# Will this change to a Trainium2 kernel pass its check?

The kernel runs 3 model parts in a row (loftr, wavlm, wan) on the 8 cores of one Trainium2 chip. It is written with Tile and Bass and kept as a source tree under src/, which a build step joins into one file. The check builds it, runs it in the instruction-level simulator with the race detector on, and compares the outputs with a reference. The source before the change passes.

## The change

~~~diff
--- a/src/common/matmul.py
+++ b/src/common/matmul.py
@@ -13,7 +13,7 @@
                 wait(t, k)
             ins = nc.tensor.matmul(
                 bank[:, t * n : (t + 1) * n],
-                lhsT=w[:, k, (first + t) * 128 : (first + t + 1) * 128],
+                lhsT=(w(k) if callable(w) else w[:, k, :])[:, (first + t) * 128 : (first + t + 1) * 128],
                 rhs=x(k) if callable(x) else x[:, k, :],
                 start=False,
                 stop=last and k == ks[-1],
--- a/src/common/norms.py
+++ b/src/common/norms.py
@@ -26,11 +26,21 @@
     h.act.then(h.nc.scalar.activation(out, x, ACT.Ln, bias=eps, scale=scale))
     return h.act.up(h.nc.scalar.activation(out, out, ACT.Exp, bias=factor, scale=-0.5))
 def gain_and_bias(h, *, x, out, gain, bias, kt, chunks=()):
-    h.dve.wait(h.dve, h.dve.n)
+    nc, act, dve = h.nc, h.act, h.dve
+    have = dve.n
+    act.wait(dve, have)
+    dve.wait(dve, have)
     for k in range(kt):
         dst = chunks[k // 3][:, k % 3, :] if chunks else out[:, k, :]
-        ins = h.nc.vector.tensor_scalar(dst, x[:, k, :], gain[:, k : k + 1], bias[:, k : k + 1], ALU.mult, ALU.add)
+        g, b = gain[:, k : k + 1], bias[:, k : k + 1]
+        if k % 3 == 2:
+            act.up(nc.scalar.activation(dst, x[:, k, :], ACT.Identity, bias=b, scale=g))
+        else:
+            ins = nc.vector.tensor_scalar(dst, x[:, k, :], g, b, ALU.mult, ALU.add)
+        if k % 3 == 1:
+            dve.up(ins)
         if chunks and k % 3 == 2:
-            h.dve.holds(chunks[k // 3], at=h.dve.up(ins))
-    return h.dve.n if chunks else h.dve.up(ins)
+            dve.holds(chunks[k // 3], at=dve.n)
+            act.holds(chunks[k // 3], at=act.n)
+    return [(dve, dve.n), (act, act.n)]
 
--- /dev/null
+++ b/src/common/warm.py
@@ -0,0 +1,6 @@
+def warm(h, k, bank, count):
+    rhs = k["ident"][:, :].unsqueeze(1).to_broadcast([128, 4, 128])
+    for _ in range(count):
+        ins = h.nc.tensor.matmul(bank[:, :], lhsT=k["ident"][:, :], rhs=rhs, start=True, stop=True)
+    return h.pe.up(ins)
+
--- a/src/loftr/attend.py
+++ b/src/loftr/attend.py
@@ -2,8 +2,9 @@
 from src.loftr.config import HEADS, KT, N, NA, PAIRS
 ALU, ACT = mybir.AluOpType, mybir.ActivationFunctionType
 BF16 = mybir.dt.bfloat16
-def inside(h, k, t):
+def inside(h, k, t, q):
     nc, pe, dve = h.nc, h.pe, h.dve
+    pe.wait(dve, q)
     mask = k["causal"][:, :].unsqueeze(1).to_broadcast([N, 6, N])
     for part in range(2):
         bank = h.bank[4 + part]
--- a/src/loftr/close.py
+++ b/src/loftr/close.py
@@ -21,7 +21,8 @@
     return norms.gain_and_bias(h, x=t["l_n"], out=t["l_h"], gain=k["vecs"][:, G_M : G_M + KT], bias=k["vecs"][:, B_M : B_M + KT], kt=KT)
 def feed_forward(h, k, t, have):
     nc, pe, act, dve = h.nc, h.pe, h.act, h.dve
-    pe.wait(dve, have)
+    for lane, count in have:
+        pe.wait(lane, count)
     hid = []
     for part in range(2):
         bank = h.bank[6 + part]
--- a/src/loftr/front.py
+++ b/src/loftr/front.py
@@ -61,33 +61,34 @@
         x = e[rows, :].rearrange("p (k n) -> p k n", **shape)
         ins = nc.vector.scalar_tensor_tensor(out, z, 1.0, x, ALU.add, ALU.max)
     return dve.up(ins)
-def project(h, s, k, t, have):
+def _weights(h, s, name):
+    def wait(tile, kk):
+        if tile == 0 and kk in (0, KT // 2):
+            h.pe.wait(*s.at["l", name, kk // (KT // 2)])
+    return wait
+def keys_values(h, s, k, t, have):
     nc, pe, act, dve = h.nc, h.pe, h.act, h.dve
     hT = t["l_h"]
-    pe.wait(dve, have)
+    for lane, count in have:
+        pe.wait(lane, count)
     pe.wait(s.small, s.small.n)
-    def weights(name):
-        def wait(tile, kk):
-            if tile == 0 and kk in (0, KT // 2):
-                pe.wait(*s.at["l", name, kk // (KT // 2)])
-        return wait
     matmul.bias_cols(nc, h.bank[3][:, 0:480], t["l_bias"][0:6, 1, :], k["pick80"], 6, N)
-    keys = pe.up(matmul.weight_cols(nc, h.bank[3], t["l_wk"], hT, range(KT), 6, N, wait=weights("k")))
-    ins = matmul.token_rows(nc, h.bank[4:6], hT, t["l_wv"], t["l_bv"], k["ones"], KT, N, 384, wait=weights("v"))
-    vals = pe.up(ins)
-    matmul.bias_cols(nc, h.bank[6][:, 0:480], t["l_bias"][0:6, 0, :], k["pick80"], 6, N)
-    qs = pe.up(matmul.weight_cols(nc, h.bank[6], t["l_wq"], hT, range(KT), 6, N, wait=weights("q")))
+    keys = pe.up(matmul.weight_cols(nc, h.bank[3], t["l_wk"], hT, range(KT), 6, N, wait=_weights(h, s, "k")))
+    vals = pe.up(matmul.token_rows(nc, h.bank[4:6], hT, t["l_wv"], t["l_bv"], k["ones"], KT, N, 384, wait=_weights(h, s, "v")))
     kT = feature_map(h, h.bank[3], keys, t["l_e1"], [(slice(0, 128), t["l_kT"][:, :, :])])
     act.wait(pe, vals)
     for part in range(2):
         src = h.bank[4 + part][0:N, 0:384].rearrange("p (a b) -> p a b", b=64)
         ins = nc.scalar.copy(t["l_v1"][:, part * 6 : part * 6 + 6, 0:64], src)
-    v1 = act.up(ins)
-    qbd = feature_map(
+    return kT, act.up(ins)
+def queries(h, k, t):
+    nc, pe = h.nc, h.pe
+    matmul.bias_cols(nc, h.bank[6][:, 0:480], t["l_bias"][0:6, 0, :], k["pick80"], 6, N)
+    qs = pe.up(matmul.weight_cols(nc, h.bank[6], t["l_wq"], t["l_h"], range(KT), 6, N))
+    return feature_map(
         h, h.bank[6], qs, t["l_e2"],
         [(slice(0, 64), t["l_qbd"][0:64, :, 0, :]), (slice(64, 128), t["l_qbd"][64:128, :, 1, :])],
     )
-    return kT, v1, qbd
 def states(h, k, t, kT, v1):
     nc, pe, act, dve = h.nc, h.pe, h.act, h.dve
     pe.wait(dve, kT)
--- a/src/loftr/layer.py
+++ b/src/loftr/layer.py
@@ -1,4 +1,5 @@
 from src.common import consts, vectors
+from src.common.warm import warm
 from src.common.lanes import GELU, LN_EXP
 from src.loftr import attend, close, front
 def _names(t, *names):
@@ -24,24 +25,28 @@
         h.pe.wait(h.pool, picks)
         h.act.wait(h.pool, zeroed)
         h.dve.wait(h.pool, zeroed)
-        kT, v1, qbd = front.project(h, s, k, t, have)
+        kT, v1 = front.keys_values(h, s, k, t, have)
         front.states(h, k, t, kT, v1)
-        h.pe.holds(*_names(t, "xrow", "kT", "knat", "v1", "h", "wk", "wv", "wq", "bias", "bv", "vrows"), *h.bank)
+        used = [*h.bank[0:6], h.bank[7]]
+        h.pe.holds(*_names(t, "xrow", "kT", "knat", "v1", "h", "wk", "wv", "bias", "bv", "vrows"), *used)
         h.pe.holds(*(k[n] for n in ("ident", "ones", "pick80")))
-        h.dve.holds(*_names(t, "xT", "c", "sq", "rs", "n", "h", "kT", "e1", "e2", "qbd", "v1", "send"), *h.bank)
+        h.dve.holds(*_names(t, "xT", "c", "sq", "rs", "n", "h", "kT", "e1", "v1", "send"), *used)
         h.dve.holds(*(k[n] for n in ("ident", "ones", "vecs")))
-        h.act.holds(*_names(t, "c", "sq", "e1", "e2", "v1", "knat", "send"), *h.bank)
-        h.pool.holds(*(k[n] for n in ("flip", "swap", "causal", "pick80", "pick64", "earlier", "every", "percore", "cols", "table", "eye")))
+        h.act.holds(*_names(t, "c", "sq", "e1", "v1", "knat", "send", "n", "h"), k["vecs"], *used)
+        h.pool.holds(t["l_qbd"], *(k[n] for n in ("flip", "swap", "causal", "pick80", "pick64", "earlier", "every", "percore", "cols", "table", "eye")))
 def inside(h, k, t):
     with h.section("loftr_inside"):
-        attend.inside(h, k, t)
-        vectors.turn(h, k["vecs"], t["l_vrows"], 12, 24, k["ident"], h.bank[6])
-        h.pe.holds(*_names(t, "kT", "qbd", "vrows"), k["ident"], *h.bank[4:7])
-        h.dve.holds(t["l_sm"], k["causal"], k["vecs"], *h.bank[4:7])
+        attend.inside(h, k, t, front.queries(h, k, t))
+        vectors.turn(h, k["vecs"], t["l_vrows"], 12, 24, k["ident"], h.bank[7])
+        warm(h, k, h.bank[7], 4)
+        h.pe.holds(*_names(t, "kT", "qbd", "vrows", "wq", "h", "bias"), k["ident"], k["pick80"], *h.bank[4:8])
+        h.act.holds(t["l_e2"])
+        h.dve.holds(*_names(t, "sm", "e2", "qbd"), k["causal"], k["vecs"], *h.bank[4:8])
 def prefix(h, k, t):
     with h.section("loftr_prefix"):
         attend.before(h, k, t)
-        h.pe.holds(t["l_got"], k["earlier"], k["every"], *h.bank[0:2])
+        warm(h, k, h.bank[7], 10)
+        h.pe.holds(t["l_got"], k["earlier"], k["every"], k["ident"], *h.bank[0:2], h.bank[7])
         h.act.holds(t["l_pre"], h.bank[0])
         h.dve.holds(t["l_pre"], h.bank[1])
 def closing(h, k, t):
@@ -54,7 +59,7 @@
         h.pe.holds(*_names(t, "sm", "v1", "qbd", "pab", "mix", "mixT", "x1b", "sq", "h", "hid", "wo", "wup", "wdown", "bias"), *h.bank)
         h.pe.holds(*(k[n] for n in ("ident", "ones", "pick80")))
         h.dve.holds(*_names(t, "rs", "mix", "x1", "xT", "c", "sq", "n", "h", "y"), k["vecs"], *h.bank)
-        h.act.holds(*_names(t, "mixT", "x1", "x1b", "c", "sq", "hid"), *h.bank)
+        h.act.holds(*_names(t, "mixT", "x1", "x1b", "c", "sq", "hid", "n", "h"), k["vecs"], *h.bank)
 def rows_out(h, k, t):
     with h.section("loftr_rows"):
         close.token_major(h, k, t)
--- a/src/schedule.py
+++ b/src/schedule.py
@@ -35,12 +35,14 @@
     wavlm.zeros(h, k, w)
     exchange.scatter(tc, (l["l_got"][:, :], l["l_send"][:, :]), pattern=exchange.ROWS)
     loftr.inside(h, k, l)
+    with h.section("small_wavlm", [s.late]):
+        wavlm_loads.small_loads(h, s.late, nc.scalar, k, w, ins)
     loftr.prefix(h, k, l)
     exchange.scatter(tc, (l["l_pab"][:, :], l["l_pre"][:, :]), pattern=exchange.ROWS)
-    with s.block(h, "stream_wavlm", gate=l["l_pab"], small=s.late):
+    with h.section("small_wan", [s.late]):
+        wan_loads.vector_rows(h, s.late, nc.scalar, k["rows2"], ins)
+    with s.block(h, "stream_wavlm", gate=l["l_pab"]):
         loftr_front.later_loads(s, l, ins, ("mdown",))
-        wavlm_loads.small_loads(h, s.late, nc.sync, k, w, ins)
-        wan_loads.vector_rows(h, s.late, nc.sync, k["rows2"], ins)
         wavlm_loads.loads(s, w, ins)
         wan_loads.slot_columns(h, s, n, ins)
     loftr.closing(h, k, l)
@@ -49,47 +51,50 @@
     wavlm.project(h, s, k, w, l["l_y"], l["l_y"][:, :, 0:NA])
     exchange.gather(tc, (flat(w["w_kg"]), flat3(w["w_ks"])), (w["w_vg"][:, :, :], w["w_vs"][:, :]))
     loftr.rows_out(h, k, l)
+    wan.keep_warm(h, k, 14)
+    wavlm.attention(h, s, k, w, l["l_y"], l["l_y"][:, :, 0:NA])
     with s.block(h, "stream_mod", gate=w["w_vg"], small=s.late):
+        wan_loads.mem_rows(s, n, ins)
         wavlm_loads.ffn_loads(s, w, ins)
         wan_loads.mod_columns(s, n, ins, 0)
         wan_loads.mod_columns(s, n, ins, 1)
         wan_loads.late_small(h, s.late, nc.sync, n, ins)
-    wavlm.attention(h, s, k, w, l["l_y"], l["l_y"][:, :, 0:NA])
     exchange.gather(tc, *((flat(w[f"w_xg{c}"]), flat3(w[f"w_nb{c}"])) for c in range(2)))
+    wan.mem_columns(h, k, n)
     wan.modulation(h, k, n)
     exchange.gather(tc, (n["n_modg"][:, :].rearrange("p (r c) -> p r c", r=8), n["n_msend"][:, :]))
     exchange.quiet_gather(tc, y0_all[:, :, :], l["l_ynat"][:, :], "R p f -> S R p f", w["w_xg1"][:, :, :, :])
     with s.block(h, "stream_cross", gate=w["w_xg1"]):
         wan_loads.cross_columns(s, n, ins)
+        wan_loads.square(s, n, ins, "cq", range(0, 1))
     wavlm.feed_forward(h, k, w)
     exchange.scatter(tc, *((flat(w[f"w_parts{c}"]), flat(w[f"w_part{c}"])) for c in range(2)))
     wan.spread(h, k, n)
-    wan.fold(h, n, range(0, 4))
-    wan.mem_columns(h, k, n)
+    wan.fold(h, n, range(0, 6))
+    wan.cross_project(h, k, n)
     with s.block(h, "stream_o", gate=w["w_parts1"]):
-        wan_loads.square(s, n, ins, "cq", range(0, 3))
+        wan_loads.square(s, n, ins, "cq", range(1, 4))
     wavlm.finish(h, k, w)
+    exchange.quiet_gather(
+        tc, n["n_kv2g"][:, :, :, :, :].rearrange("p t a r c -> p (t a) r c"), flat(n["n_kvs2"], "p t a c -> p (t a) c"),
+        "R p j c -> S p j R c", w["w_parts1"][:, :, :, :])
     wan.input_norm(h, k, n, w)
     exchange.gather(tc, (flat(n["n_ng"]), flat3(n["n_wn"])))
-    wan.fold(h, n, range(4, 6))
-    wan.cross_project(h, k, n)
-    with s.block(h, "stream_cq", gate=n["n_ng"], small=s.late):
-        wan_loads.rope_rows(h, s.late, nc.sync, n, ins)
-        wan_loads.square(s, n, ins, "cq", range(3, 4))
-        wan_loads.square(s, n, ins, "o", range(0, 2))
+    with s.block(h, "stream_cq", gate=n["n_ng"]):
+        wan_loads.square(s, n, ins, "o", range(0, 3))
+    wan.rope_tables(h, k, n)
+    wan.keep_warm(h, k, 8)
     wan.queries_keys(h, k, n)
     exchange.gather(tc, (n["n_sg"][:, :], n["n_srow"][:, :]), pattern="R p f -> S (R p) f")
-    exchange.quiet_gather(
-        tc, n["n_kv2g"][:, :, :, :, :].rearrange("p t a r c -> p (t a) r c"), flat(n["n_kvs2"], "p t a c -> p (t a) c"),
-        "R p j c -> S p j R c", n["n_sg"][:, :])
-    wan.rope_tables(h, k, n)
     wan.values_rope(h, k, n)
+    wan.keep_warm(h, k, 6, bank=5)
     with s.block(h, "stream_co", gate=n["n_sg"]):
-        wan_loads.square(s, n, ins, "o", range(2, 4))
+        wan_loads.square(s, n, ins, "o", range(3, 4))
         wan_loads.square(s, n, ins, "co", range(0, 2))
     wan.self_attention(h, k, n)
     exchange.scatter(tc, (flat(n["n_recv"]), flat(n["n_send"])))
     wan.cross_keys(h, k, n)
+    wan.keep_warm(h, k, 8)
     wan.zeros(h, n)
     wavlm.rows_out(h, k, w)
     with s.block(h, "stream_last", gate=n["n_recv"]):
@@ -99,6 +104,7 @@
         wan_loads.feed_forward(s, n, ins)
     exchange.gather(tc, *((flat(n[f"n_hg{c}"]), flat3(n[f"n_h3{c}"])) for c in range(4)))
     exchange.quiet_gather(tc, y1_all[:, :, :], w["w_ynat"][:, :], "R p f -> S R p f", n["n_hg3"][:, :, :, :])
+    wan.keep_warm(h, k, 10)
     wan.feed_forward(h, k, n)
     exchange.scatter(tc, *((flat(n[f"n_parts{c}"]), flat(n[f"n_part{c}"])) for c in range(4)))
     y0 = outs[0]
--- a/src/wan/layer.py
+++ b/src/wan/layer.py
@@ -1,5 +1,6 @@
 from src.common import ffn
 from src.common.lanes import GELU, LN_EXP
+from src.common.warm import warm
 from src.wan import close, crosskv, mod, qkv, rope, selfatt, tokens
 from src.wan.config import B_UP, KA, KB, KT, QA, QB, UP_ROWS, UP_TILES
 def _names(t, *ns):
@@ -15,6 +16,10 @@
         mod.columns(h, k, t, h.bank[7])
         h.pe.holds(*_names(t, "wmod", "sc"), h.bank[7])
         h.dve.holds(t["n_msend"], k["vecs2"], h.bank[7])
+def keep_warm(h, k, count, bank=7):
+    with h.section("warm"):
+        warm(h, k, h.bank[bank], count)
+        h.pe.holds(k["ident"], h.bank[bank])
 def mem_columns(h, k, t):
     with h.section("wan_mem"):
         crosskv.turn_mem(h, k, t, h.bank[0:3])
@@ -41,6 +46,7 @@
 def fold(h, t, rows):
     with h.section("wan_fold"):
         mod.fold(h, t, rows)
+        h.act.holds(*_names(t, "raw", "mods", "junk32"))
         h.dve.holds(*_names(t, "raw", "mods", "wf", "junk32"))
 def rope_tables(h, k, t):
     with h.section("wan_tables"):
@@ -62,12 +68,16 @@
         h.dve.holds(*_names(t, "kq", "bslot"), k["vecs2"], *h.bank[0:6])
 def values_rope(h, k, t):
     with h.section("wan_rope"):
+        done = []
+        for i, slot in enumerate((KA, KB, QA, QB)):
+            done.append(rope.rotate(
+                h, k, t, at=qkv.AT[slot], n=qkv.WIDTH[slot], bank=h.bank[i], buffer=i % 2, free=done[i - 2] if i > 1 else 0,
+                table=512 if slot == QB else 0))
         qkv.values(h, t)
-        for i, slot in enumerate((KA, KB, QA, QB)):
-            rope.rotate(h, k, t, at=qkv.AT[slot], n=qkv.WIDTH[slot], bank=h.bank[i], have=0, table=512 if slot == QB else 0)
         h.pe.holds(*_names(t, "ng", "wf", "kq"), k["swap"], *h.bank[0:4], *h.bank[6:8])
         h.act.holds(t["n_v"], *h.bank[6:8])
-        h.dve.holds(*_names(t, "v", "kq", "cs", "t1", "t2", "rot"), *h.bank[0:4], *h.bank[6:8])
+        h.pool.holds(*_names(t, "kq", "cs", "t1"))
+        h.dve.holds(*_names(t, "v", "cs", "t1", "t2", "rot"), *h.bank[0:4], *h.bank[6:8])
 def self_attention(h, k, t):
     with h.section("wan_selfatt"):
         keys, rq = selfatt.scales(h, k, t)
@@ -87,9 +97,9 @@
         x3b = tokens.cross_output(h, k, t, cmix)
         tokens.second_norm(h, k, t, x3b)
         h.table(GELU)
-        h.pe.holds(*_names(t, "mixB", "bias", "x2b", "sq", "q2p", "k2T", "p2", "pT2", "kv2g", "cmix", "wco", "x3b"))
+        h.pe.holds(*_names(t, "mixB", "bias", "x2b", "sq", "q2p", "k2T", "p2", "pT2", "kv2g", "cmix", "wco0", "wco1", "wco2", "wco3", "x3b"))
         h.pe.holds(k["pick64"], k["ones"], k["ident"], *h.bank)
-        h.act.holds(*_names(t, "x2", "x2b", "sq", "rs", "p2", "neg", "tot", "pT2", "cmix", "x3", "x3b", "c"), *h.bank)
+        h.act.holds(*_names(t, "x2", "x2b", "sq", "rs", "p2", "neg", "tot", "pT2", "cmix", "x3", "x3b", "c", "n", "mods"), *h.bank)
         h.dve.holds(*_names(t, "mixB", "x2", "mods", "q2p", "rs", "neg", "tot", "p2", "pT2", "cmix", "x3", "c", "n"), w["w_y"], *h.bank)
 def feed_forward(h, k, t):
     with h.section("wan_ffn"):
--- a/src/wan/loads.py
+++ b/src/wan/loads.py
@@ -4,6 +4,7 @@
 def slots(me):
     return (me // 2) * 3 + (me % 2) * 2, (me // 2) * 3 + 1
 def vector_rows(h, lane, engine, rows, ins):
+    lane.holds(rows)
     def up(dst, src):
         lane.up(engine.dma_start(out=dst, in_=src), 16)
     def lines(name):
@@ -20,8 +21,9 @@
     up(rows[G_CQ : G_CQ + 12, :], lines("g_cqn"))
     up(rows[G_CK : G_CK + 12, :], lines("g_ckn"))
     up(rows[B_UP : B_UP + 5, 0:112], ins["wan_b_up"].rearrange("(n p) -> n p", p=112))
+def mem_rows(s, t, ins):
+    s.halves(("n", "mem"), t["n_mem"], ins["wan_mem"], parts=1)
 def cross_columns(s, t, ins):
-    s.halves(("n", "mem"), t["n_mem"], ins["wan_mem"], parts=1)
     for i, name in enumerate(("w_ck", "w_cv")):
         s.load(t["n_wckv"][:, :, i * 192 : i * 192 + 192], weight_view(ins["wan_" + name]), t["n_wckv"])
 def mod_columns(s, t, ins, part):
@@ -35,9 +37,8 @@
         s.load(t["n_raw"][:, :, i, :], weight_view(ins["wan_" + name])[:, :, bass.ds(first * 128, 256)], t["n_raw"])
 def square(s, t, ins, name, parts):
     src = weight_view(ins["wan_w_" + name])
-    for i in parts:
-        rows = slice(3 * i, 3 * i + 3)
-        s.load(t["n_w" + name][:, rows, :], src[:, rows, :], t["n_w" + name])
+    for q in parts:
+        s.load(t[f"n_w{name}{q}"][:, :, :], src[:, 3 * q : 3 * q + 3, :], t[f"n_w{name}{q}"])
 def feed_forward(s, t, ins):
     s.load(t["n_wup"][:, :, :], weight_view(ins["wan_w_up"]), t["n_wup"])
     s.load(t["n_wdown"][:, :, :], ins["wan_w_down"].rearrange("(k p) n -> p k n", p=112), t["n_wdown"])
@@ -46,12 +47,10 @@
         lane.up(engine.dma_start(out=t["n_bias"][:, i, :], in_=ins["wan_" + name].rearrange("(n p) -> n p", p=128)), 16)
     for i, name in enumerate(("b_ck", "b_cv")):
         lane.up(engine.dma_start(out=t["n_bckv"][0:1, i * 192 : i * 192 + 192], in_=ins["wan_" + name].unsqueeze(0)), 16)
-    lane.holds(t["n_bias"], t["n_bckv"])
-def rope_rows(h, lane, engine, t, ins):
     half = h.me(engine) % 2
     for i, name in enumerate(("cos", "sin")):
         src = ins["wan_" + name].rearrange("(a p) d -> p a d", p=128)
         lane.up(engine.dma_start(out=t["n_csn"][:, i * 6 : i * 6 + 4, :], in_=src), 16)
         lane.up(engine.dma_start(out=t["n_csn"][:, i * 6 + 4 : i * 6 + 6, :], in_=src[:, bass.ds(half * 2, 2), :]), 16)
-    lane.holds(t["n_csn"])
+    lane.holds(t["n_bias"], t["n_bckv"], t["n_csn"])
 
--- a/src/wan/mod.py
+++ b/src/wan/mod.py
@@ -49,15 +49,20 @@
     dve.then(ins)
     return dve.up(nc.vector.tensor_tensor(t["n_bslot"][:, 0:6], t["n_bslot"][:, 0:6], k["vecs2"][:, B_SLOT : B_SLOT + 6], ALU.add))
 def fold(h, t, rows):
-    nc, dve = h.nc, h.dve
-    half = h.me(nc.vector) % 2
+    nc, act, dve = h.nc, h.act, h.dve
     wf = t["n_wf"][:, :, :, :].rearrange("p k (a e) c -> p k a e c", e=2)
+    halves = [h.me(e) % 2 for e in (nc.scalar, nc.vector)]
+    done = []
     for kk in rows:
         for slot in range(2):
-            at = half * 128 if slot == 0 else (1 - half) * 128
-            top, low = (t["n_raw"][:, i, :, bass.ds(at, 128)] for i in (kk, 6 + kk))
+            at = [x * 128 if slot == 0 else (1 - x) * 128 for x in halves]
+            low = t["n_raw"][:, 6 + kk, :, bass.ds(at[0], 128)]
+            top = t["n_raw"][:, kk, :, bass.ds(at[1], 128)]
             tmp = t["n_junk32"][:, slot, :, :]
-            dve.then(nc.vector.tensor_scalar(tmp, low, t["n_mods"][:, SCALE1 + 6 + kk : SCALE1 + 7 + kk], None, ALU.mult))
-            dve.then(nc.vector.scalar_tensor_tensor(
-                wf[:, kk, :, slot, :], top, t["n_mods"][:, SCALE1 + kk : SCALE1 + kk + 1], tmp, ALU.mult, ALU.add))
+            if len(done) > 1:
+                act.wait(dve, done[-2])
+            have = act.up(nc.scalar.activation(tmp, low, ACT.Copy, scale=t["n_mods"][:, SCALE1 + 6 + kk : SCALE1 + 7 + kk]))
+            dve.wait(act, have)
+            done.append(dve.up(nc.vector.scalar_tensor_tensor(
+                wf[:, kk, :, slot, :], top, t["n_mods"][:, SCALE1 + kk : SCALE1 + kk + 1], tmp, ALU.mult, ALU.add)))
 
--- a/src/wan/plan.py
+++ b/src/wan/plan.py
@@ -1,9 +1,9 @@
 from src.common.arena import BF16, F32
 ROWS = [
     ("n_wmod", [128, 12, 1152], BF16, "W1", 36864),
-    ("n_wo", [128, 12, 1536], BF16, "W1", 0),
-    ("n_wcq", [128, 12, 1536], BF16, "W1", 36864),
-    ("n_wco", [128, 12, 1536], BF16, "W2", 0),
+    *((f"n_wo{q}", [128, 3, 1536], BF16, "W1", 9216 * q) for q in range(4)),
+    *((f"n_wcq{q}", [128, 3, 1536], BF16, "W1", 36864 + 9216 * q) for q in range(4)),
+    *((f"n_wco{q}", [128, 3, 1536], BF16, "W2", 9216 * q) for q in range(4)),
     ("n_wup", [128, 12, 560], BF16, "W1", 0),
     ("n_wdown", [112, 5, 1536], BF16, "W1", 13440),
     *((f"n_hg{c}", [128, 8, 3, 64], BF16, "W1", 36864 + 3072 * c) for c in range(4)),
@@ -32,14 +32,14 @@
     ("n_bckv", [1, 384], BF16, "CK", 8544),
     ("n_wn", [128, 6, 64], BF16, "AC", 29888),
     ("n_ng", [128, 8, 6, 64], BF16, "W2", 18432),
-    ("n_csn", [128, 12, 64], BF16, "AC", 35264),
+    ("n_csn", [128, 12, 64], BF16, "W1", 64512),
     ("n_dup", [128, 12, 128], BF16, "W2", 24576),
     ("n_cs", [128, 2, 768], BF16, "WM", 24576),
     ("n_kq", [128, 1792], BF16, "WM", 0),
     ("n_rot", [128, 1792], BF16, "WM", 3584),
     ("n_sqr", [128, 2, 512], BF16, "WM", 7168),
-    ("n_t1", [128, 512], BF16, "WM", 9216),
-    ("n_t2", [128, 512], BF16, "WM", 10240),
+    ("n_t1", [128, 2, 512], BF16, "WM", 9216),
+    ("n_t2", [128, 2, 512], BF16, "AC", 33472),
     ("n_rk", [128, 512], F32, "WM", 11264),
     ("n_p", [128, 3, 512], BF16, "WM", 13312),
     ("n_v", [128, 4, 256], BF16, "WM", 16384),
--- a/src/wan/rope.py
+++ b/src/wan/rope.py
@@ -14,15 +14,17 @@
         lane, copy = (act, nc.scalar.copy) if b else (dve, nc.vector.tensor_copy)
         lane.wait(pe, turned)
         lane.up(copy(t["n_cs"][:, b, :], view))
-def rotate(h, k, t, *, at, n, bank, have, table=0):
-    nc, pe, dve = h.nc, h.pe, h.dve
+def rotate(h, k, t, *, at, n, bank, buffer, free, table=0):
+    nc, pe, dve, pool = h.nc, h.pe, h.dve, h.pool
     x = t["n_kq"][:, at : at + n]
-    pe.wait(dve, have)
     done = pe.up(nc.tensor.matmul(bank[:, 0:n], lhsT=k["swap"][:, :], rhs=x, start=True, stop=True))
     cos, sin = (t["n_cs"][:, i, table : table + n] for i in (0, 1))
-    dve.wait(dve, dve.n)
-    nc.vector.tensor_tensor(t["n_t1"][:, 0:n], x, cos, ALU.mult)
+    t1, t2 = (t[name][:, buffer, 0:n] for name in ("n_t1", "n_t2"))
+    pool.wait(dve, free)
+    first = pool.up(nc.gpsimd.tensor_tensor(t1, x, cos, ALU.mult))
     dve.wait(pe, done)
-    dve.then(nc.vector.tensor_tensor(t["n_t2"][:, 0:n], bank[:, 0:n], sin, ALU.mult))
-    return dve.up(nc.vector.tensor_tensor(t["n_rot"][:, at : at + n], t["n_t1"][:, 0:n], t["n_t2"][:, 0:n], ALU.add))
+    dve.wait(dve, free)
+    dve.then(nc.vector.tensor_tensor(t2, bank[:, 0:n], sin, ALU.mult))
+    dve.wait(pool, first)
+    return dve.up(nc.vector.tensor_tensor(t["n_rot"][:, at : at + n], t1, t2, ALU.add))
 
--- a/src/wan/tokens.py
+++ b/src/wan/tokens.py
@@ -5,6 +5,8 @@
 ALU, ACT = mybir.AluOpType, mybir.ActivationFunctionType
 def tiles(bank, n=N):
     return bank[:, 0 : 6 * n].rearrange("p (k n) -> p k n", n=n)
+def quarters(t, name):
+    return lambda k: t[f"n_w{name}{k // 3}"][:, k % 3, :]
 def gated(h, t, *, banks, done, gate, base, out):
     nc, dve = h.nc, h.dve
     counts = []
@@ -26,9 +28,9 @@
         j, i = divmod(head, 3)
         return t["n_mixB"][:, j, :] if i == 1 else recv[:, 2 * j + i // 2, 0, :]
     done = matmul.square(
-        h, banks=h.bank[2:4], w=t["n_wo"], x=mix, bias=t["n_bias"][:, 0, :], pick=k["pick64"],
+        h, banks=h.bank[2:4], w=quarters(t, "o"), x=mix, bias=t["n_bias"][:, 0, :], pick=k["pick64"],
         ready=[lambda: pe.wait(dve, mixB), lambda: None])
-    pe.holds(t["n_wo"], t["n_recv"], at=done[1])
+    pe.holds(*(t[f"n_wo{q}"] for q in range(4)), t["n_recv"], at=done[1])
     x2 = gated(h, t, banks=h.bank[2:4], done=done, gate=GATE1, base=lambda b: y, out="n_x2")
     counts = []
     for b in range(2):
@@ -39,9 +41,9 @@
     nc, pe, act, dve = h.nc, h.pe, h.act, h.dve
     banks = h.bank[5:7]
     done = matmul.square(
-        h, banks=banks, w=t["n_wcq"], x=t["n_x2b"], bias=t["n_bias"][:, 1, :], pick=k["pick64"],
+        h, banks=banks, w=quarters(t, "cq"), x=t["n_x2b"], bias=t["n_bias"][:, 1, :], pick=k["pick64"],
         ready=halves(lambda c: pe.wait(act, c), x2b))
-    pe.holds(t["n_wcq"], at=done[1])
+    pe.holds(*(t[f"n_wcq{q}"] for q in range(4)), at=done[1])
     total = h.bank[7][:, 0:N]
     for b, bank in enumerate(banks):
         act.wait(pe, done[b])
@@ -91,7 +93,7 @@
 def cross_output(h, k, t, cmix):
     nc, pe, act, dve = h.nc, h.pe, h.act, h.dve
     done = matmul.square(
-        h, banks=h.bank[2:4], w=t["n_wco"], x=t["n_cmix"], bias=t["n_bias"][:, 2, :], pick=k["pick64"],
+        h, banks=h.bank[2:4], w=quarters(t, "co"), x=t["n_cmix"], bias=t["n_bias"][:, 2, :], pick=k["pick64"],
         ready=halves(lambda c: pe.wait(*c), cmix))
     x3b = []
     for b in range(2):
--- a/src/wavlm/attend.py
+++ b/src/wavlm/attend.py
@@ -5,10 +5,10 @@
 def window_attention(h, s, k, t):
     nc, pe, act, dve = h.nc, h.pe, h.act, h.dve
     first = (h.me(nc.tensor) // 4) * 4
-    window = h.me(nc.scalar) // 4
+    window = h.me(nc.sync) // 4
     vg = t["w_vg"][:, :, :].rearrange("p (w a b) f -> p w a b f", w=2, a=2)
     for b in range(2):
-        s.v.up(nc.scalar.dma_start(out=t["w_vn"][b * 64 : b * 64 + 64, :, :], in_=vg[:, window, :, b, :]), 16)
+        s.v.up(nc.sync.dma_start(out=t["w_vn"][b * 64 : b * 64 + 64, :, :], in_=vg[:, window, :, b, :]), 16)
     s.v.holds(t["w_vn"], t["w_vg"])
     def score(pair, out):
         nc.tensor.matmul(out, lhsT=k["flip"][:, :], rhs=t["w_pos"][:, pair, :], start=True, stop=False, skip_group_check=True)
--- a/src/wavlm/close.py
+++ b/src/wavlm/close.py
@@ -22,7 +22,8 @@
     act.wait(dve, x1)
     x1b = act.up(nc.scalar.copy(t["w_x1b"][:, :, :], t["w_x1"][:, :, :]))
     have = _norm(h, k, t, "w_x1", "w_x1b", x1b, G_A, B_A, "w_n")
-    act.wait(dve, have)
+    act.wait(*have[0])
+    act.wait(*have[1])
     for c in range(2):
         act.holds(t[f"w_nb{c}"], at=act.up(nc.scalar.copy(t[f"w_nb{c}"][:, :, :], t["w_n"][:, 3 * c : 3 * c + 3, :])))
 def finish(h, k, t):
--- a/src/wavlm/layer.py
+++ b/src/wavlm/layer.py
@@ -29,7 +29,7 @@
         h.table(GELU)
         h.pe.holds(*_names(t, "kg", "qbd", "pos", "p", "vn", "pT", "mixT", "wo", "bias", "x1b", "sq"), *used)
         h.pe.holds(*(k[n] for n in ("ident", "flip", "pick64", "ones")))
-        h.act.holds(*_names(t, "p", "pT", "neg", "sum", "mixT", "x1", "x1b", "c", "sq", "rs", "n"), *used)
+        h.act.holds(*_names(t, "p", "pT", "neg", "sum", "mixT", "x1", "x1b", "c", "sq", "rs", "n"), k["vecs2"], *used)
         h.dve.holds(*_names(t, "p", "pT", "neg", "sum", "vn", "mixT", "x1", "c", "rs", "n"), src, k["vecs2"], *used)
 def feed_forward(h, k, t):
     with h.section("wavlm_ffn"):
@@ -47,7 +47,7 @@
         close.finish(h, k, t)
         h.pe.holds(*_names(t, "parts0", "parts1", "bias", "x2b", "sq"), k["pick64"], k["ident"], k["ones"], *used)
         h.dve.holds(*_names(t, "x2", "n", "c", "rs", "y"), k["vecs2"], *used)
-        h.act.holds(*_names(t, "x2", "x2b", "c", "sq", "rs"), *used)
+        h.act.holds(*_names(t, "x2", "x2b", "c", "sq", "rs", "y"), k["vecs2"], *used)
 def rows_out(h, k, t):
     with h.section("wavlm_rows"):
         close.token_major(h, k, t)
~~~

## Review

The change moves norms onto two lanes, adds warm matmuls, reorders src/schedule.py and moves n_csn and n_t2. How do the lanes count, wait and hold tiles, and what does a section do with them?

~~~text
$ cat -n src/common/lanes.py | sed -n '1,49p'
1	from contextlib import contextmanager
2	LN_EXP, GELU = "natural_log_exp_and_others", "gelu_apprx_tanh_and_others"
3	class Lane:
4	    def __init__(self, tc, engine, name):
5	        self.e, self.sem, self.n, self.held = engine, tc.alloc_semaphore(name), 0, []
6	    def up(self, ins, by=1):
7	        ins.then_inc(self.sem, by)
8	        self.n += by
9	        return self.n
10	    def then(self, ins):
11	        self.wait(self, self.up(ins))
12	        return self.n
13	    def wait(self, lane, count):
14	        if count:
15	            self.e.wait_ge(lane.sem, count)
16	    def holds(self, *tensors, at=None):
17	        self.held.append((at, [t[:] for t in tensors]))
18	class Hands:
19	    def __init__(self, tc):
20	        self.tc, self.nc = tc, tc.nc
21	        nc = tc.nc
22	        self.pe, self.act, self.dve, self.pool = (
23	            Lane(tc, e, n) for e, n in ((nc.tensor, "pe"), (nc.scalar, "act"), (nc.vector, "dve"), (nc.gpsimd, "pool"))
24	        )
25	        self.sp = Lane(tc, nc.sync, "sp")
26	        self.lanes = [self.pe, self.act, self.dve, self.pool, self.sp]
27	        self._me = {}
28	        self.bank = [nc.alloc_psum_tensor(f"bank{i}", [128, 512]) for i in range(8)]
29	    def me(self, engine):
30	        key = str(engine.engine)
31	        if key not in self._me:
32	            self._me[key] = engine.partition_id()
33	        return self._me[key]
34	    def table(self, name):
35	        self.nc.scalar.preload_act_table_set(name)
36	    @contextmanager
37	    def section(self, name, extra=()):
38	        done = {}
39	        lanes = [*self.lanes, *extra]
40	        for lane in lanes:
41	            lane.n, lane.held = 0, []
42	        with self.tc.tile_critical(name=name, done=done):
43	            yield
44	            for lane in lanes:
45	                assert lane.n or not lane.held, f"{name}: {lane.sem} holds tensors but never counts"
46	                if lane.n:
47	                    done[(lane.sem, lane.n)] = []
48	                for at, tensors in lane.held:
49	                    done.setdefault((lane.sem, at or lane.n), []).extend(tensors)
~~~

The counts of the lanes in self.lanes and extra restart at zero in every section, and lines 45 to 49 hand each lane's last count and held tensors to the tile_critical of the section. How does src/wan/plan.py place n_csn, n_t2 and the square weights, and which tiles share their regions?

~~~text
$ cat -n src/wan/plan.py | sed -n '1,72p'
1	from src.common.arena import BF16, F32
2	ROWS = [
3	    ("n_wmod", [128, 12, 1152], BF16, "W1", 36864),
4	    ("n_wo", [128, 12, 1536], BF16, "W1", 0),
5	    ("n_wcq", [128, 12, 1536], BF16, "W1", 36864),
6	    ("n_wco", [128, 12, 1536], BF16, "W2", 0),
7	    ("n_wup", [128, 12, 560], BF16, "W1", 0),
8	    ("n_wdown", [112, 5, 1536], BF16, "W1", 13440),
9	    *((f"n_hg{c}", [128, 8, 3, 64], BF16, "W1", 36864 + 3072 * c) for c in range(4)),
10	    *((f"n_part{c}", [128, 8, 3, 64], BF16, "W1", 49152 + 3072 * c) for c in range(4)),
11	    *((f"n_parts{c}", [128, 8, 3, 64], BF16, "W1", 61440 + 3072 * c) for c in range(4)),
12	    ("n_raw", [128, 12, 3, 256], BF16, "WM", 0),
13	    ("n_wckv", [128, 12, 384], BF16, "WM", 18432),
14	    ("n_wf", [128, 6, 6, 128], BF16, "WF", 0),
15	    ("n_mem", [128, 2, 1536], BF16, "W1", 18432),
16	    ("n_memT", [128, 12, 256], BF16, "W1", 24576),
17	    ("n_junk", [128, 1536], BF16, "W2", 27648),
18	    ("n_junk32", [128, 2, 3, 128], F32, "W2", 30720),
19	    ("n_kvs2", [128, 2, 2, 192], BF16, "AC", 23744),
20	    ("n_kv2g", [128, 2, 2, 8, 192], BF16, "AC", 0),
21	    ("n_k2T", [128, 12, 256], BF16, "AC", 12288),
22	    ("n_modg", [128, 72], F32, "CK", 15456),
23	    ("n_mods", [128, 72], F32, "CK", 15744),
24	    ("n_sc", [128, 12], BF16, "CK", 16032),
25	    ("n_mod0", [128, 12], BF16, "CK", 16064),
26	    ("n_bslot", [128, 8], F32, "CK", 16096),
27	    ("n_btmp", [128, 6], F32, "CK", 16320),
28	    ("n_msend", [128, 9], F32, "CK", 16160),
29	    ("n_gg", [128, 12], F32, "CK", 16224),
30	    ("n_r2", [128, 2], F32, "CK", 16288),
31	    ("n_bias", [12, 4, 128], BF16, "CK", 7264),
32	    ("n_bckv", [1, 384], BF16, "CK", 8544),
33	    ("n_wn", [128, 6, 64], BF16, "AC", 29888),
34	    ("n_ng", [128, 8, 6, 64], BF16, "W2", 18432),
35	    ("n_csn", [128, 12, 64], BF16, "AC", 35264),
36	    ("n_dup", [128, 12, 128], BF16, "W2", 24576),
37	    ("n_cs", [128, 2, 768], BF16, "WM", 24576),
38	    ("n_kq", [128, 1792], BF16, "WM", 0),
39	    ("n_rot", [128, 1792], BF16, "WM", 3584),
40	    ("n_sqr", [128, 2, 512], BF16, "WM", 7168),
41	    ("n_t1", [128, 512], BF16, "WM", 9216),
42	    ("n_t2", [128, 512], BF16, "WM", 10240),
43	    ("n_rk", [128, 512], F32, "WM", 11264),
44	    ("n_p", [128, 3, 512], BF16, "WM", 13312),
45	    ("n_v", [128, 4, 256], BF16, "WM", 16384),
46	    ("n_pT", [128, 4, 768], BF16, "WM", 18432),
47	    ("n_srow", [1, 1024], BF16, "AC", 25280),
48	    ("n_sg", [8, 1024], BF16, "AC", 31424),
49	    ("n_neg", [128, 6], F32, "AC", 23296),
50	    ("n_tot", [128, 6], F32, "AC", 23328),
51	    ("n_rq", [128, 6], F32, "AC", 23360),
52	    ("n_send", [128, 8, 2, 64], BF16, "AC", 18432),
53	    ("n_recv", [128, 8, 2, 64], BF16, "AC", 20480),
54	    ("n_mixB", [128, 4, 64], BF16, "AC", 22784),
55	    ("n_x2", [128, 12, 64], F32, "W2", 36864),
56	    ("n_x2b", [128, 12, 64], BF16, "W2", 39936),
57	    ("n_x3", [128, 12, 64], F32, "W2", 41472),
58	    ("n_x3b", [128, 12, 64], BF16, "W2", 44544),
59	    ("n_q2p", [128, 6, 4, 64], BF16, "WM", 0),
60	    ("n_p2", [128, 6, 256], BF16, "WM", 3072),
61	    ("n_pT2", [128, 12, 128], BF16, "WM", 6144),
62	    ("n_cmix", [128, 12, 64], BF16, "WM", 9216),
63	    ("n_c", [128, 12, 64], F32, "WM", 10752),
64	    ("n_sq", [128, 12, 64], BF16, "WM", 13824),
65	    ("n_n", [128, 12, 64], BF16, "WM", 15360),
66	    *((f"n_h3{c}", [128, 3, 64], BF16, "WM", 16896 + 384 * c) for c in range(4)),
67	    ("n_rs", [128, 64], F32, "AC", 22528),
68	    ("n_hid", [112, 5, 512], BF16, "WM", 18432),
69	    ("n_y", [128, 12, 64], BF16, "WM", 0),
70	    ("n_ynat", [128, 768], BF16, "WM", 3072),
71	    ("n_yall", [128, 8, 768], BF16, "AC", 0),
72	]
~~~

src/wan/plan.py line 5 runs n_wcq from W1 36864 over 12 * 1536 * 2 = 36864 bytes to 73728; the moved n_csn at W1 64512 lies within the fourth quarter, 36864 + 27648 = 64512. The changed src/schedule.py puts rope_tables after stream_o and stream_cq. Open hazards: n_csn under n_wcq3; bank 7 after vectors.turn with warm behind it; Act sharing of normed tiles; t1 and t2 buffers; window on the sync queue. Does src/common/vectors.py leave the vector engine reading bank 7 when warm begins?

~~~text
$ cat -n src/common/vectors.py | sed -n '1,12p'
1	from concourse import mybir
2	BF16 = mybir.dt.bfloat16
3	def load_rows(lane, engine, rows, vectors):
4	    for vec, row in vectors:
5	        n = vec.shape[0] // 128
6	        lane.up(engine.dma_start(out=rows[row : row + n, :], in_=vec.rearrange("(n p) -> n p", p=128)), 16)
7	def turn(h, cols, rows, first, count, identity, bank):
8	    nc = h.nc
9	    view = bank[:, 0:64].bitcast(BF16)[:, 0:count]
10	    turned = h.pe.up(nc.tensor.transpose(view, rows[0:count, :], identity[0:count, 0:count]))
11	    h.dve.wait(h.pe, turned)
12	    return h.dve.up(nc.vector.tensor_copy(cols[:, first:count], view[:, first:count]))
~~~

vectors.py lines 10 to 12 have the vector engine copy the turned bank after a wait on Pe, and warm issues Pe matmuls without a wait. In src/wan/rope.py, which engine reads n_csn in tables?

~~~text
$ cat -n src/wan/rope.py | sed -n '1,27p'
1	from concourse import mybir
2	ALU = mybir.AluOpType
3	BF16 = mybir.dt.bfloat16
4	def tables(h, k, t, banks):
5	    nc, pe, act, dve = h.nc, h.pe, h.act, h.dve
6	    out = t["n_dup"][:, :, :].rearrange("p a (i u) -> p a i u", u=2)
7	    dup = dve.up(nc.vector.tensor_copy(out, t["n_csn"][:, :, :].unsqueeze(3).to_broadcast([128, 12, 64, 2])))
8	    pe.wait(dve, dup)
9	    for b, bank in enumerate(banks):
10	        view = bank[:, 0:384].bitcast(BF16)
11	        for i in range(6):
12	            ins = nc.tensor.transpose(view[:, i * 128 : i * 128 + 128], t["n_dup"][:, b * 6 + i, :], k["ident"][:, :])
13	        turned = pe.up(ins)
14	        lane, copy = (act, nc.scalar.copy) if b else (dve, nc.vector.tensor_copy)
15	        lane.wait(pe, turned)
16	        lane.up(copy(t["n_cs"][:, b, :], view))
17	def rotate(h, k, t, *, at, n, bank, have, table=0):
18	    nc, pe, dve = h.nc, h.pe, h.dve
19	    x = t["n_kq"][:, at : at + n]
20	    pe.wait(dve, have)
21	    done = pe.up(nc.tensor.matmul(bank[:, 0:n], lhsT=k["swap"][:, :], rhs=x, start=True, stop=True))
22	    cos, sin = (t["n_cs"][:, i, table : table + n] for i in (0, 1))
23	    dve.wait(dve, dve.n)
24	    nc.vector.tensor_tensor(t["n_t1"][:, 0:n], x, cos, ALU.mult)
25	    dve.wait(pe, done)
26	    dve.then(nc.vector.tensor_tensor(t["n_t2"][:, 0:n], bank[:, 0:n], sin, ALU.mult))
27	    return dve.up(nc.vector.tensor_tensor(t["n_rot"][:, at : at + n], t["n_t1"][:, 0:n], t["n_t2"][:, 0:n], ALU.add))
~~~

tables reads n_csn on the vector engine at line 7, after stream_o in schedule order. Which files of lib/concourse mention races or overwritten tensors?

~~~text
$ grep -rnE '(?i)race_detect|RaceDetect|class .*Race|data race|clobber|stale' lib/concourse
(library or docs, not printed)
~~~

The grep pointed to lib/concourse/race_detector.pyi lines 41 to 54, for the exception classes, and 112. Does the detector report a matmul write to a PSUM bank that another engine still reads, and under which class?

~~~text
$ cat -n lib/concourse/race_detector.pyi | sed -n '36,112p'
(library or docs, not printed)
~~~

race_detector.pyi lines 44 to 49 give a class, PsumBankConflict, to unordered accesses by two engines to one PSUM bank in the same quadrant of 32 partitions. Whether an overwritten tile is caught at a read is still open. Do docs/ describe a check for reads of memory that another tensor has overwritten?

~~~text
$ grep -rnE '(?i)overlap|another tensor|overwrit|uninitiali[sz]ed|alloc_sbuf_tensor_at|unwritten' docs
(library or docs, not printed)
~~~

docs/trainium-docs/programming-models/02-tile.md lines 154 and 160 speak of aliases placed by alloc_sbuf_tensor_at and of tensors left out of done. What does Tile do with aliases?

~~~text
$ cat -n docs/trainium-docs/programming-models/02-tile.md | sed -n '140,180p'
(library or docs, not printed)
~~~

02-tile.md lines 149 to 169 say that, with done=, Tile orders accesses at a section's edges to tensors that alloc_sbuf_tensor_at put on shared bytes under different names, and that the kernel orders the instructions of a body against each other. Does the interpreter raise when a read meets bytes last written through another tensor, and where in lib/concourse is that raised?

~~~text
$ grep -rnE '(?i)last written (by|through)|belongs to another|written through|wrong tensor|different tensor|another tensor|under another name|uninitialized (read|memory)|BadRead' lib/concourse
(library or docs, not printed)
~~~

The grep pointed to bass_interp_rust.pyi lines 461 to 462. gain_and_bias now returns a list of two lane counts; which callers in src/ use its result, and how do they wait?

~~~text
$ grep -rnE 'gain_and_bias|_norm\(|have\b.*=|wait\(dve, have|in have' src
src/wan/tokens.py:62:    have = []
src/wan/tokens.py:104:def second_norm(h, k, t, x3b):
src/wan/tokens.py:110:    return norms.gain_and_bias(
src/wan/layer.py:51:def input_norm(h, k, t, w):
src/wan/layer.py:53:        close.input_norm(h, k, t, w, lambda i: None)
src/wan/layer.py:67:            rope.rotate(h, k, t, at=qkv.AT[slot], n=qkv.WIDTH[slot], bank=h.bank[i], have=0, table=512 if slot == QB else 0)
src/wan/layer.py:88:        tokens.second_norm(h, k, t, x3b)
src/wan/layer.py:98:        have = ffn.up(h, x=x, w=t["n_wup"], bias=bias, hid=t["n_hid"], tiles=UP_TILES, rows=UP_ROWS, banks=h.bank)
src/wan/layer.py:100:        ffn.down(h, hid=t["n_hid"], w=t["n_wdown"], part=part, tiles=UP_TILES, rows=UP_ROWS, banks=h.bank, have=have, reuse=UP_TILES)
src/wan/close.py:6:def input_norm(h, k, t, w, ready):
src/wan/close.py:15:    have = gated(h, t, banks=h.bank[0:2], done=done, gate=GATE2, base=lambda b: t["n_x3"][:, 6 * b : 6 * b + 6, :], out="n_x2")
src/wan/close.py:18:        act.wait(dve, have[b])
src/wan/crosskv.py:19:        have = lane.up(copy(t["n_memT"][:, b * 4 : b * 4 + 4, :], view.rearrange("p (k r) -> p k r", r=256)))
src/wan/rope.py:17:def rotate(h, k, t, *, at, n, bank, have, table=0):
src/wan/rope.py:20:    pe.wait(dve, have)
src/wan/qkv.py:11:    squares, have, sums = {}, {}, []
src/wan/qkv.py:41:        have[slot] = dve.up(nc.vector.tensor_scalar(
src/wavlm/layer.py:38:        have = ffn.up(h, x=x, w=t["w_wup"], bias=bias, hid=t["w_hid"], tiles=FF_TILES, rows=128, banks=h.bank)
src/wavlm/layer.py:40:        ffn.down(h, hid=t["w_hid"], w=t["w_wdown"], part=_names(t, "part0", "part1"), tiles=FF_TILES, rows=128, banks=h.bank, have=have, reuse=FF_TILES)
src/wavlm/close.py:6:def _norm(h, k, t, x, xb, count, gain, bias, out):
src/wavlm/close.py:12:    return norms.gain_and_bias(h, x=t["w_c"], out=t[out], gain=k["vecs2"][:, gain : gain + KT], bias=k["vecs2"][:, bias : bias + KT], kt=KT)
src/wavlm/close.py:24:    have = _norm(h, k, t, "w_x1", "w_x1b", x1b, G_A, B_A, "w_n")
src/wavlm/close.py:25:    act.wait(dve, have)
src/wavlm/close.py:37:    _norm(h, k, t, "w_x2", "w_x2b", x2b, G_M, B_M, "w_y")
src/schedule.py:72:    wan.input_norm(h, k, n, w)
src/common/norms.py:28:def gain_and_bias(h, *, x, out, gain, bias, kt, chunks=()):
src/loftr/layer.py:23:        have = front.first_norm(h, k, t, x)
src/loftr/layer.py:51:        have = close.second_norm(h, k, t, x1b)
src/loftr/close.py:15:def second_norm(h, k, t, x1b):
src/loftr/close.py:21:    return norms.gain_and_bias(h, x=t["l_n"], out=t["l_h"], gain=k["vecs"][:, G_M : G_M + KT], bias=k["vecs"][:, B_M : B_M + KT], kt=KT)
src/loftr/close.py:24:    pe.wait(dve, have)
src/loftr/front.py:43:def first_norm(h, k, t, have):
src/loftr/front.py:50:    return norms.gain_and_bias(h, x=t["l_n"], out=t["l_h"], gain=k["vecs"][:, G_A : G_A + KT], bias=k["vecs"][:, B_A : B_A + KT], kt=KT)
src/loftr/front.py:67:    pe.wait(dve, have)
src/loftr/attend.py:17:        have = dve.up(nc.vector.tensor_tensor(out, bank[0:N, 0:480].rearrange("p (a n) -> p a n", n=N), mask, ALU.mult))
src/loftr/attend.py:52:        have = dve.up(nc.vector.tensor_tensor(out, src[:, :, 0:64], den.unsqueeze(2).to_broadcast([N, 6, 64]), ALU.mult))
src/loftr/attend.py:53:    pe.wait(dve, have)
~~~

In the diff, the callers of gain_and_bias that wait on its result wait on both counts. Is ACT imported in src/wan/mod.py, and where do activations with Copy or a tensor scale occur in src/?

~~~text
$ grep -rnE 'ACT, |ACT\b.*=|, ACT|ACT\.Copy|ACT\.Identity|\.activation\(' src
src/wan/tokens.py:5:ALU, ACT = mybir.AluOpType, mybir.ActivationFunctionType
src/wan/tokens.py:48:        sq = act.up(nc.scalar.activation(t["n_sq"][:, 6 * b : 6 * b + 6, :], tiles(bank), ACT.Square))
src/wan/crosskv.py:5:ALU, ACT = mybir.AluOpType, mybir.ActivationFunctionType
src/wan/crosskv.py:39:        act.then(nc.scalar.activation(t["n_junk"][:, :], src, ACT.Square, accum_out=t["n_r2"][:, tt : tt + 1]))
src/wan/crosskv.py:63:                ins = nc.scalar.activation(out, src, ACT.Copy, scale=g)
src/wan/mod.py:4:ALU, ACT = mybir.AluOpType, mybir.ActivationFunctionType
src/wan/mod.py:8:    half = act.up(nc.scalar.activation(t["n_mods"][:, 0:12], cond, ACT.Tanh, scale=0.5))
src/wan/qkv.py:3:ALU, ACT = mybir.AluOpType, mybir.ActivationFunctionType
src/wan/qkv.py:39:        squares[slot] = act.up(nc.scalar.activation(t["n_sqr"][:, i % 2, 0:n], out, ACT.Square, bias=t["n_bslot"][:, slot : slot + 1]))
src/wan/selfatt.py:5:ALU, ACT = mybir.AluOpType, mybir.ActivationFunctionType
src/wan/selfatt.py:76:    act.up(nc.scalar.activation(
src/wan/selfatt.py:77:        send[:, :, 0, :], h.bank[0][:, :].rearrange("p (s t) -> p s t", s=8), ACT.Identity, bias=t["n_bslot"][:, VA : VA + 1]))
src/wavlm/qkv.py:5:ALU, ACT = mybir.AluOpType, mybir.ActivationFunctionType
src/wavlm/qkv.py:44:    act.up(nc.scalar.activation(t["w_qbd"][0:64, :, 0, :], view[0:64], ACT.Copy, scale=0.125))
src/common/ffn.py:2:ACT = mybir.ActivationFunctionType
src/common/ffn.py:17:                counts.append(act.up(nc.scalar.activation(
src/common/ffn.py:18:                    hid[0:rows, i, :], banks[i][0:rows, :], ACT.Gelu_apprx_tanh, bias=bias[0:rows, i : i + 1])))
src/common/softmax.py:2:ALU, ACT = mybir.AluOpType, mybir.ActivationFunctionType
src/common/softmax.py:7:    return h.act.up(h.nc.scalar.activation(p, scores, ACT.Exp, bias=neg, scale=scale, accum_out=total))
src/common/norms.py:3:ACT = mybir.ActivationFunctionType
src/common/norms.py:17:    squared = act.up(nc.scalar.activation(sq, c, ACT.Square))
src/common/norms.py:26:    h.act.then(h.nc.scalar.activation(out, x, ACT.Ln, bias=eps, scale=scale))
src/common/norms.py:27:    return h.act.up(h.nc.scalar.activation(out, out, ACT.Exp, bias=factor, scale=-0.5))
src/loftr/close.py:4:ALU, ACT = mybir.AluOpType, mybir.ActivationFunctionType
src/loftr/close.py:31:        hid.append(act.up(nc.scalar.activation(
src/loftr/close.py:32:            t["l_hid"][:, part * 6 : part * 6 + 6, :], bank[:, 0:480].rearrange("p (k n) -> p k n", n=N), ACT.Gelu_apprx_tanh)))
src/loftr/front.py:4:ALU, ACT = mybir.AluOpType, mybir.ActivationFunctionType
src/loftr/front.py:56:    up = act.up(nc.scalar.activation(e[:, :], e[:, :], ACT.Exp))
src/loftr/attend.py:3:ALU, ACT = mybir.AluOpType, mybir.ActivationFunctionType
~~~

mod.py line 4 imports ACT, and crosskv.py line 63 already passes Copy a tensor scale. bass_interp_rust.pyi lines 461 to 462 described the check on reads; what exactly does it compare?

~~~text
$ cat -n lib/concourse/bass_interp_rust.pyi | sed -n '440,500p'
(library or docs, not printed)
~~~

bass_interp_rust.pyi states that a read of another tensor's bytes raises by default. Two faults stand: bank 7 in loftr_inside and n_csn under n_wcq3, the former far earlier in the schedule. Which failure does the check report?

## Verdict

1. The change splits loftr queries off, adds warm matmuls, spreads norms, fold and rope over more engines, and moves n_csn and streams.
2. Heaviest: loftr_inside. Before, turn (vectors.py 10-12) was the last user of bank 6. Now turn uses bank 7: Pe transposes, DVE waits for Pe and copies the bank to vecs. Directly behind it, warm issues start=True matmuls over all of bank 7 on Pe without a wait on DVE. With done=, 02-tile.md line 169 leaves the order among a body's own instructions to the kernel. DVE's read and Pe's write are unordered: it fires as a data race (PsumBankConflict).
3. Also fires, later: n_csn at W1 64512 to 66048 lies inside n_wcq3, 36864 + 27648 = 64512 to 73728. stream_o loads quarters 1 to 3 before rope_tables reads n_csn on DVE (rope.py 7): a bad read. The bank 7 fault stands much earlier in the schedule, so it likely stops the run first.
4. Closed: fold's Act waits for done[-2] on the same slot; rotate waits on free for t1 and t2; gain_and_bias makes Act wait for DVE, and the callers that use its result wait for both lanes; ACT is imported (mod.py 4).
5. Open, weighed low: queue order after moving small loads to Act and w_vn to sync; the earlier quiet_gather.

Forecast: data race.

## The check

~~~text
tile_stack_loftr_wavlm_wan.py: 37 modules, 1865 lines
E   concourse.bass_interp.WorkerRaceCondition: Worker process crashed during simulation: 1 (exit code 1), 2 (exit code 1), 3 (exit code 1), 4 (exit code 1), 5 (exit code 1), 6 (exit code 1), 7 (exit code 1), 8 (exit code 1)
E   Worker 1 raised bass_rust.PsumBankConflict: PSUM bank conflict (core 0): DVE READ(bank7) and the earlier PE WRITE(bank7) both use PSUM bank 7, partitions 0-31, and nothing orders them: the earlier instruction is PE instruction #136 and engine DVE is only synchronized with PE instructions through #132. Two engines may not access one 2048-byte PSUM bank within the same 32-partition quadrant at the same time, reads included and whether or not their bytes overlap (here partitions 0-127 on PE and 0-127 on DVE): the bank is one single-ported RAM per partition and the hardware does not arbitrate. On trn2 the NEFF runs to completion and NRT reports TRAINIUM_NC_ERROR_TYPE_PSUM_COLLISION (NRT_EXEC_COMPLETED_WITH_ERR, code 1004), a colliding read can return corrupted data and a colliding Activation or DVE write is mostly dropped; measured for every pairing of a PE write, an Activation read or write and a DVE read or write in one block, clean across quadrants and across banks. Order the two with a semaphore wait, or put them on different banks. (neuron-cc's scheduler fences such pairs, in a 
E   Prior Instruction I-568 :  PE Matmult out=[dt.float32@bank7_set:[[512, 128], [1, 512]]] in=[dt.bfloat16@timed_kernel/ident_94_set:[[128, 128], [0, 4], [1, 128]], dt.bfloat16@timed_kernel/ident_94_set:[[128, 128], [1, 128]]] start_tensor_calc=True stop_tensor_calc=True tile_size=(128, 128) tile_position=(0, 0)  update:S[pe]++1 layer=timed_kernel
E   Current Instruction I-564 : DVE TensorCopy wait:S[pe]>=15 out=[dt.float32@timed_kernel/vecs_105_set+12:[[24, 128], [1, 12]]] in=[dt.bfloat16@bank7_set+12:[[1024, 128], [1, 12]]]  update:S[dve]++1 layer=timed_kernel
E   Prior WRITE AP: PhysicalAccessPattern(ap=[[512, 128], [1, 512]], offset=0, dtype=dt.float32, dynamic_ap_info=None, memref='bank7', memsetref='bank7_set', shape_register=None, bass_ap=None)
E   Current READ AP: PhysicalAccessPattern(ap=[[1024, 128], [1, 12]], offset=12, dtype=dt.bfloat16, dynamic_ap_info=None, memref='bank7', memsetref='bank7_set', shape_register=None, bass_ap=None)
E   Prior Instruction Traceback:
E     File "test_sim_stack_loftr_wavlm_wan.py", line 1161, in test_tile_stack_loftr_wavlm_wan
E       _rtest()
E     File "test_sim_stack_loftr_wavlm_wan.py", line 867, in test_tile_stack_loftr_wavlm_wan
E       _ret = tile_stack_loftr_wavlm_wan_kernel(tc, ins, outs)
E     File "src/main.py:19, in tile_stack_loftr_wavlm_wan_kernel
E       schedule__run(tc, ins, outs)
E     File "src/schedule.py:37, in schedule__run
E       loftr_layer__inside(h, k, l)
E     File "src/loftr/layer.py:41, in loftr_layer__inside
E       common_warm__warm(h, k, h.bank[7], 4)
E     File "src/common/warm.py:4, in common_warm__warm
E       ins = h.nc.tensor.matmul(bank[:, :], lhsT=k["ident"][:, :], rhs=rhs, start=True, stop=True)
E   Current Instruction Traceback:
E     File "test_sim_stack_loftr_wavlm_wan.py", line 1161, in test_tile_stack_loftr_wavlm_wan
E       _rtest()
E     File "test_sim_stack_loftr_wavlm_wan.py", line 867, in test_tile_stack_loftr_wavlm_wan
E       _ret = tile_stack_loftr_wavlm_wan_kernel(tc, ins, outs)
E     File "src/main.py:19, in tile_stack_loftr_wavlm_wan_kernel
E       schedule__run(tc, ins, outs)
E     File "src/schedule.py:37, in schedule__run
E       loftr_layer__inside(h, k, l)
E     File "src/loftr/layer.py:40, in loftr_layer__inside
E       common_vectors__turn(h, k["vecs"], t["l_vrows"], 12, 24, k["ident"], h.bank[7])
E     File "src/common/vectors.py:12, in common_vectors__turn
E       return h.dve.up(nc.vector.tensor_copy(cols[:, first:count], view[:, first:count]))
E   (The other workers' errors are in this exception's `raised`, and on stderr.)
1 failed
~~~

## Finding the cause

The run confirmed the bank 7 fault and names a DVE read at vectors.py line 12 against the Pe write at warm.py line 4, which a different bank for turn would separate. Bank 6 is free at that point, because attend.inside makes Pe wait for the queries. Does the race end with turn back on bank 6?

The message names PSUM bank 7: the DVE TensorCopy of src/common/vectors.py line 12 reads it, the PE Matmult of src/common/warm.py line 4 writes it, and DVE is synchronized with PE only through instruction 132 while the write is instruction 136. In loftr_inside, src/loftr/layer.py line 40 turns l_vrows in bank 7, and line 41 starts four warm matmuls on the same bank. PE issues them behind the transpose without a wait for the copy. Before the change, turn used bank 6 and no PE work followed it in the section; the change moved turn to bank 7 and put warm behind it. Bank 6 now holds the query projection, but attend.inside makes PE wait for q, which feature_map counts after its last read of bank 6.

~~~diff
--- a/src/loftr/layer.py
+++ b/src/loftr/layer.py
@@ -37,7 +37,7 @@
 def inside(h, k, t):
     with h.section("loftr_inside"):
         attend.inside(h, k, t, front.queries(h, k, t))
-        vectors.turn(h, k["vecs"], t["l_vrows"], 12, 24, k["ident"], h.bank[7])
+        vectors.turn(h, k["vecs"], t["l_vrows"], 12, 24, k["ident"], h.bank[6])
         warm(h, k, h.bank[7], 4)
         h.pe.holds(*_names(t, "kT", "qbd", "vrows", "wq", "h", "bias"), k["ident"], k["pick80"], *h.bank[4:8])
         h.act.holds(t["l_e2"])
~~~

The bank 7 conflict should disappear, because turn and warm no longer share a bank and the query reads of bank 6 are already waited for. The run then likely stops at rope_tables with a read of n_csn whose bytes n_wcq3 has overwritten, since stream_o loads that quarter first.

~~~text
tile_stack_loftr_wavlm_wan.py: 37 modules, 1865 lines
E   concourse.bass_interp.WorkerFailure: Worker process crashed during simulation: 1 (exit code 1), 2 (exit code 1), 3 (exit code 1), 4 (exit code 1), 5 (exit code 1), 6 (exit code 1), 7 (exit code 1), 8 (exit code 1)
E   Worker 1 raised RuntimeError: Attempt to read data for sbuf tensor timed_kernel/n_csn_233 (id: 146) accessed memory that's potentially conflicting with
E     - timed_kernel/n_wcq3_191 (debug: Some(OpDebugInfo(OpDebugInfoData { op_name: None, tensorizer_id: None, filename: Some("tile_stack_loftr_wavlm_wan.py"), lineno: Some(25), bass_funcname: Some("common_arena__Arena.place"), kernel_name: Some("test_tile_stack_loftr_wavlm_wan:timed_kernel"), 
E    [len(self.mem_ids) = 185]
E   caused by RuntimeError: in instruction I-1850: OpDebugInfo(OpDebugInfoData { op_name: None, tensorizer_id: None, filename: Some("tile_stack_loftr_wavlm_wan.py"), lineno: Some(1132), bass_funcname: Some("wan_rope__tables"), kernel_name: Some("test_tile_stack_loftr_wavlm_wan:timed_kernel"), 
E   (The other workers' errors are in this exception's `raised`, and on stderr.)
1 failed
~~~

The race ended; the read of n_csn in tables now meets bytes of n_wcq3, because stream_o loads that quarter before rope_tables runs. Of its outputs, n_cs overlaps n_wckv, which cross_project reads, and n_dup overlaps n_wco2. Does the run pass with rope_tables directly behind cross_project, ahead of stream_o?

The message names a read of n_csn in wan_rope__tables whose bytes potentially conflict with n_wcq3. In src/wan/plan.py the change moved n_csn to W1 64512, and n_wcq3 starts at 36864 + 9216 * 3 = 64512 too, so n_csn's 12 * 64 * 2 = 1536 bytes lie at its head. In src/schedule.py the changed stream_o loads quarters 1 to 3 of cq, while rope_tables stands later, behind stream_cq. Tile orders these aliases as the schedule lists them: late_small fills n_csn in stream_mod, stream_o writes n_wcq3 over it, then the vector engine reads n_csn. Before the change n_csn lay in AC, apart from W1. With these placements and this stream_o, the tables belong before stream_o, but after cross_project, since n_cs at WM 24576 overlaps n_wckv, which ends at 27648.

~~~diff
--- a/src/schedule.py
+++ b/src/schedule.py
@@ -72,6 +72,7 @@
     wan.spread(h, k, n)
     wan.fold(h, n, range(0, 6))
     wan.cross_project(h, k, n)
+    wan.rope_tables(h, k, n)
     with s.block(h, "stream_o", gate=w["w_parts1"]):
         wan_loads.square(s, n, ins, "cq", range(1, 4))
     wavlm.finish(h, k, w)
@@ -82,7 +83,6 @@
     exchange.gather(tc, (flat(n["n_ng"]), flat3(n["n_wn"])))
     with s.block(h, "stream_cq", gate=n["n_ng"]):
         wan_loads.square(s, n, ins, "o", range(0, 3))
-    wan.rope_tables(h, k, n)
     wan.keep_warm(h, k, 8)
     wan.queries_keys(h, k, n)
     exchange.gather(tc, (n["n_sg"][:, :], n["n_srow"][:, :]), pattern="R p f -> S (R p) f")
~~~

The read of n_csn precedes the load of n_wcq3, which Tile then holds back until the vector engine has finished with n_csn. Cross_project already waits for a later load of the same queue, so no new block is expected. The check likely passes.

~~~text
tile_stack_loftr_wavlm_wan.py: 37 modules, 1865 lines
Relative error of output 0 in the simulator: 3.018e-03
Relative error of output 1 in the simulator: 8.437e-03
Relative error of output 2 in the simulator: 8.072e-03
1 passed
~~~

The fix was run again with one part left out at a time (lines of the changed kernel):
- src/loftr/layer.py:40: needed; without it: E   concourse.bass_interp.WorkerRaceCondition: Worker process crashed during simulation: 1 (exit code 1), 2 (exit code 1), 3 (exit code 1), 4 (exit code 1), 5 (exit code 1), 6 (exit code 1), 7 (exit c
- src/schedule.py:75: needed; without it: E   concourse.bass_interp.WorkerFailure: Worker process crashed during simulation: 1 (exit code 1), 2 (exit code 1), 3 (exit code 1), 4 (exit code 1), 5 (exit code 1), 6 (exit code 1), 7 (exit code 1)
- src/schedule.py:85: needed; without it: E   concourse.bass_interp.WorkerFailure: Worker process crashed during simulation: 1 (exit code 1), 2 (exit code 1), 3 (exit code 1), 4 (exit code 1), 5 (exit code 1), 6 (exit code 1), 7 (exit code 1)

## Why

The changed kernel carried two faults. In loftr_inside, turn used PSUM bank 7 and warm followed on that bank; PE issued its matmuls without waiting for the DVE copy in vectors.py. The first run reported PsumBankConflict; with turn on bank 6 it was gone, and leaving that edit out brought back a WorkerRaceCondition. The next run stopped in rope_tables: n_csn and n_wcq3 both begin at W1 64512, and stream_o loaded n_wcq3 before the read. With rope_tables ahead of stream_o the check passed; leaving out either line of that move gave a WorkerFailure.

In these runs, turn's copy failed where a later PE write to its bank did not wait for it and held where its section had none; n_csn's read failed after the cq weights overwrote it and held before that, or where n_csn lay apart.

Read before the verdict: src/common/lanes.py:1-49, src/wan/plan.py:1-72, src/common/vectors.py:1-12, src/wan/rope.py:1-27, lib/concourse/race_detector.pyi:36-112, docs/trainium-docs/programming-models/02-tile.md:140-180, lib/concourse/bass_interp_rust.pyi:440-500.
